# Will this change to a Trainium2 kernel pass its check?

The kernel runs 3 model parts in a row (nemotron, olmoe, olmo) on the 8 cores of one Trainium2 chip. It is written with Tile and Bass and kept as a source tree under src/, which a build step joins into one file. The check builds it, runs it in the instruction-level simulator with the race detector on, and compares the outputs with a reference. The source before the change passes.

## The change

~~~diff
--- /dev/null
+++ b/src/common/gains.py
@@ -0,0 +1,32 @@
+from src.common.arena import Buf
+from src.common.types import BF16, F32, P
+class Gains:
+    def __init__(self, vectors):
+        self.at, rows = {}, 0
+        for name, length in vectors:
+            self.at[name] = (rows, length // P)
+            rows += length // P
+        assert rows <= P
+        self.rows = rows
+    def plan(self, first, last):
+        return [
+            Buf("gain_rows", (self.rows, P), BF16, first, first),
+            Buf("gain16", (P, self.rows), BF16, first, last),
+            Buf("gain32", (P, self.rows), F32, first, last),
+        ]
+    def load(self, p):
+        for name, (row, n) in self.at.items():
+            p.nc.scalar.dma_start(out=p.arena["gain_rows"][row : row + n, :], in_=p.ins[name][:].rearrange("(j p) -> j p", p=P))
+    def build(self, p, bank):
+        nc, a = p.nc, p.arena
+        ps = a.psum(bank, (P, self.rows), BF16, "gains")
+        nc.tensor.transpose(ps[:], a["gain_rows"][:], a["ident"][: self.rows, : self.rows])
+        nc.vector.tensor_copy(a["gain16"][:], ps[:])
+        nc.vector.tensor_copy(a["gain32"][:], ps[:])
+    def f32(self, p, name):
+        row, n = self.at[name]
+        return p.arena["gain32"][:, row : row + n]
+    def bf16(self, p, name):
+        row, n = self.at[name]
+        return p.arena["gain16"][:, row : row + n]
+
--- a/src/common/program.py
+++ b/src/common/program.py
@@ -8,5 +8,6 @@
     arena: object
     stream: object
     filler: object
+    gains: object
     cols: object = None
 
--- a/src/nemotron/config.py
+++ b/src/nemotron/config.py
@@ -22,6 +22,7 @@
     "nemotron_w_up": (None, ALL),
     "nemotron_w_down": (ALL, None),
 }
+GAINS = [("nemotron_g_a", D), ("nemotron_b_a", D), ("nemotron_g_m", COLS), ("nemotron_b_m", COLS)]
 @dataclass(frozen=True)
 class Block:
     tag: str
--- a/src/nemotron/out_proj.py
+++ b/src/nemotron/out_proj.py
@@ -4,13 +4,14 @@
 def run(p, b, banks):
     nc, a, w, t = p.nc, p.arena, p.stream, b.tag
     mix = a[f"n_mixall{t}"][:].rearrange("p r (h t) -> p (r h) t", h=c.HEADS)
+    gain = p.gains.f32(p, "nemotron_g_m")
     u, sq = a[f"n_u{t}"], a[f"n_sq{t}"]
     ug = a[f"n_ug{t}"][:].rearrange("p (i t) -> p i t", i=c.TILES)
     for i in range(c.TILES):
         ps = a.psum(banks[i % 2], (P, b.n), F32, "y")
         matmul.chain(nc, ps[:], ((w["n_wo"][:, j, P * i : P * (i + 1)], mix[:, j]) for j in range(c.CH)))
         nc.vector.tensor_tensor(u[:, i], ps[:], a[f"n_xc{t}"][:, i], ALU.add)
-        nc.vector.tensor_scalar(ug[:, i, : b.n], u[:, i], a["n_gm"][:, i : i + 1], None, ALU.mult)
+        nc.vector.tensor_scalar(ug[:, i, : b.n], u[:, i], gain[:, i : i + 1], None, ALU.mult)
         nc.scalar.activation(sq[:, i], u[:, i], ACT.Square)
     st = a.psum(banks[2], (1, 2, b.n), F32, "st")
     for k, x in enumerate((u, sq)):
--- a/src/nemotron/plan.py
+++ b/src/nemotron/plan.py
@@ -40,10 +40,6 @@
     ]
     return [Buf(f"n_{name}{t}", shape, dtype, first, last.get(end_at, end_at)) for name, shape, dtype, first, end_at in table]
 BUFS = [
-    Buf("n_gb16", (P, 2 * c.CH), BF16, "n_norm", "n_norm"),
-    Buf("n_gb", (P, 2 * c.CH), F32, "n_norm", "n_norm"),
-    Buf("n_gm16", (P, 2 * c.TILES), BF16, "n_norm", "n_norm"),
-    Buf("n_gm", (P, c.TILES), F32, "n_norm", "n_out"),
     Buf("n_rope", (P, 2, 2, 64), BF16, "n_norm", "n_norm"),
     Buf("n_cos", (64, c.T), BF16, "n_norm", "n_attn"),
     Buf("n_sin", (64, c.T), BF16, "n_norm", "n_attn"),
--- a/src/nemotron/prenorm.py
+++ b/src/nemotron/prenorm.py
@@ -6,21 +6,15 @@
     x = ins["nemotron_x"]
     for k in range(3):
         nc.sync.dma_start(out=a["n_xA"][:, 1024 * k : 1024 * (k + 1)], in_=x[: c.A.n, 1024 * k : 1024 * (k + 1)])
-    vec = lambda name: ins[name][:].rearrange("(j p) -> p j", p=P)
-    for k, name in enumerate(("nemotron_g_a", "nemotron_b_a")):
-        nc.scalar.dma_start(out=a["n_gb16"][:, c.CH * k : c.CH * (k + 1)], in_=vec(name), allow_slow_non_contiguous=True)
-    for k, name in enumerate(("nemotron_g_m", "nemotron_b_m")):
-        nc.scalar.dma_start(out=a["n_gm16"][:, c.TILES * k : c.TILES * (k + 1)], in_=vec(name), allow_slow_non_contiguous=True)
     rope.load(p, ins["nemotron_cos"], ins["nemotron_sin"], c.T, c.ROPE_HALF, a["n_rope"][:])
     nc.sync.dma_start(out=a["n_xB"][:], in_=x[c.B.at :, :])
     for b in c.BLOCKS:
         nc.gpsimd.dma_start(out=a[f"n_own{b.tag}"][:], in_=x[b.at : b.at + b.n, p.cols(c.COLS)])
 def gains(p):
     nc, a = p.nc, p.arena
-    nc.vector.tensor_copy(a["n_gb"][:], a["n_gb16"][:])
-    nc.vector.tensor_copy(a["n_gm"][:], a["n_gm16"][:, : c.TILES])
     ug = a["n_ugA"][:].rearrange("p (i t) -> p i t", i=c.TILES)
-    nc.vector.tensor_copy(ug[:, :, c.A.n :], a["n_gm16"][:].rearrange("p (k i) -> p i k", k=2))
+    for k, name in enumerate(("nemotron_g_m", "nemotron_b_m")):
+        nc.vector.tensor_copy(ug[:, :, c.A.n + k], p.gains.bf16(p, name))
 def normalize(p, b):
     nc, x, stat = p.nc, p.arena[f"n_x{b.tag}"], p.arena[f"n_stat{b.tag}"]
     six = stat[:, 0:36].rearrange("p (n s) -> p n s", s=6)
@@ -39,7 +33,7 @@
             nc.tensor.transpose(ps[:, j], x[:, P * (k + j) : P * (k + j + 1)], a["ident"][: b.n, : b.n])
         for j in range(per):
             i = k + j
-            gain, bias = a["n_gb"][:, i : i + 1], a["n_gb"][:, c.CH + i : c.CH + i + 1]
+            gain, bias = (p.gains.f32(p, name)[:, i : i + 1] for name in ("nemotron_g_a", "nemotron_b_a"))
             if i % 2 == 0:
                 nc.vector.tensor_scalar(h[:, i], ps[:, j], gain, bias, ALU.mult, ALU.add)
             else:
--- a/src/olmo/config.py
+++ b/src/olmo/config.py
@@ -13,6 +13,7 @@
 SCALE = 0.088388348
 GROUP = 8
 ALL = ("core_a", "core_b", "hbm")
+GAINS = [("olmo_g_qn", COLS), ("olmo_g_kn", COLS), ("olmo_g_a2", D), ("olmo_g_m2", D)]
 SPEC = {
     "olmo_w_q": (None, ALL),
     "olmo_w_k": (None, ALL),
--- a/src/olmo/constants.py
+++ b/src/olmo/constants.py
@@ -1,24 +1,16 @@
 from src.common.types import ALU, BF16, F32, P
-from src.olmo import config as c
 def load(p):
     nc, a, ins = p.nc, p.arena, p.ins
-    at = 0
-    for name, n in (("g_qn", 2), ("g_kn", 2), ("g_a2", c.CH), ("g_m2", c.CH)):
-        src = ins[f"olmo_{name}"][:].rearrange("(i p) -> p i", p=P)
-        nc.scalar.dma_start(out=a["o_g16"][:, at : at + n], in_=src, allow_slow_non_contiguous=True)
-        at += n
     for k, name in enumerate(("cos", "sin")):
         for h in range(2):
             nc.scalar.dma_start(out=a["o_rc"][:, P * k + 64 * h : P * k + 64 * (h + 1)], in_=ins[f"olmo_{name}"][:, :])
 def run(p, bank):
     nc, a = p.nc, p.arena
-    n = 4 + 2 * c.CH
-    nc.vector.tensor_copy(a["o_gain"][:, :n], a["o_g16"][:, :n])
     raw = a["o_rc"]
     ps = a.psum(bank, (P, 2), F32, "rc")
     for k in range(2):
         nc.tensor.matmul(ps[:, k : k + 1], raw[:, P * k : P * (k + 1)], a["ones"][:1, :1], start=True, stop=True)
-    nc.vector.tensor_copy(a["o_gain"][:, 40:42], ps[:])
-    nc.vector.tensor_scalar(a["o_rot"][:], a["turn64"][:], a["o_gain"][:, 41:42], None, ALU.mult)
-    nc.vector.scalar_tensor_tensor(a["o_rot"][:], a["ident"][:], a["o_gain"][:, 40:41], a["o_rot"][:], ALU.mult, ALU.add)
+    nc.vector.tensor_copy(a["o_turn"][:], ps[:])
+    nc.vector.tensor_scalar(a["o_rot"][:], a["turn64"][:], a["o_turn"][:, 1:2], None, ALU.mult)
+    nc.vector.scalar_tensor_tensor(a["o_rot"][:], a["ident"][:], a["o_turn"][:, 0:1], a["o_rot"][:], ALU.mult, ALU.add)
 
--- a/src/olmo/finish.py
+++ b/src/olmo/finish.py
@@ -10,7 +10,7 @@
         for r in range(8):
             nc.tensor.matmul(ps[:], a["ident"][:], a["o_recv"][:, r, n * k : n * (k + 1)], start=r == 0, stop=r == 7)
         nc.vector.tensor_copy(a["o_ff"][:, half * k : half * (k + 1)].rearrange("p i b -> p (i b)"), ps[:])
-    out_proj.add_normed(p, a["o_fin"], a["o_ff"][:], a["o_x"][:], "o_fsq", "o_fr", 4 + c.CH)
+    out_proj.add_normed(p, a["o_fin"], a["o_ff"][:], a["o_x"][:], "o_fsq", "o_fr", "olmo_g_m2")
     for k in range(2):
         ps = a.psum(4 + k, (c.B, half, P), BF16, "fT")
         for i in range(half):
--- a/src/olmo/out_proj.py
+++ b/src/olmo/out_proj.py
@@ -12,7 +12,7 @@
     exchange.gather(p.tc, (a["o_yall"][:], a["o_y"][:], exchange.SLOTS))
     y = a["o_yall"][:].rearrange("p r (i b) -> p (r i) b", i=c.TILES)
     x2 = a["x2"][:].rearrange("p r (i t) -> p (r i) t", i=c.TILES)
-    add_normed(p, a["o_x"], y, x2, "o_ysq", "o_r", 4)
+    add_normed(p, a["o_x"], y, x2, "o_ysq", "o_r", "olmo_g_a2")
     nc.vector.tensor_copy(a["o_x16"][:], a["o_x"][:])
 def add_normed(p, out, y, x, sq, r, gain):
     nc, a = p.nc, p.arena
@@ -22,7 +22,7 @@
     for j in range(c.CH):
         nc.tensor.matmul(ss[:], a["ones"][:], a[sq][:, j], start=j == 0, stop=j == c.CH - 1)
     norms.rsqrt(p, a[r][:], ss[:], 1.0 / c.D, c.EPS)
-    g = a["o_gain"][:, gain : gain + c.CH].unsqueeze(2).to_broadcast(wide)
+    g = p.gains.f32(p, gain).unsqueeze(2).to_broadcast(wide)
     nc.vector.tensor_tensor(out[:], y, a[r][:].unsqueeze(1).to_broadcast(wide), ALU.mult)
     nc.vector.tensor_tensor(out[:], out[:], g, ALU.mult)
     nc.vector.tensor_tensor(out[:], out[:], x, ALU.add)
--- a/src/olmo/plan.py
+++ b/src/olmo/plan.py
@@ -4,8 +4,7 @@
 STAGES = ["o_cache", "o_qkv", "o_attn", "o_out", "o_up", "o_down", "o_end"]
 def bufs(begin, cache):
     return [
-        Buf("o_g16", (P, 64), BF16, begin, "o_end"),
-        Buf("o_gain", (P, 64), F32, begin, "o_end"),
+        Buf("o_turn", (P, 2), F32, begin, "e_norm"),
         Buf("o_rot", (P, P), BF16, begin, "o_qkv"),
         Buf("o_rc", (1, 4 * P), BF16, begin, "e_norm"),
         Buf("o_kT", (P, c.PAIRS, 2, P), BF16, cache, "o_attn"),
--- a/src/olmo/qkv.py
+++ b/src/olmo/qkv.py
@@ -18,7 +18,8 @@
     nc.vector.tensor_copy(a["o_st"][:], st[:].unsqueeze(2).to_broadcast((1, 2, c.HEADS, c.B)))
     exchange.gather(p.tc, (a["o_stall"][:], a["o_st"][:].rearrange("o k h b -> o (k h b)"), exchange.ROWS))
     for i in range(4):
-        nc.vector.tensor_scalar(a["o_qg"][:, i], raw[:, i], a["o_gain"][:, i : i + 1], None, ALU.mult)
+        g = p.gains.f32(p, "olmo_g_qn" if i < 2 else "olmo_g_kn")[:, i % 2 : i % 2 + 1]
+        nc.vector.tensor_scalar(a["o_qg"][:, i], raw[:, i], g, None, ALU.mult)
     rot = a.psum(2, (P, 2, c.PAIRS), F32, "rot")
     nc.tensor.matmul(rot[:].rearrange("p k j -> p (k j)"), a["o_rot"][:], a["o_qg"][:].rearrange("p i b -> p (i b)"), start=True, stop=True)
     nc.vector.tensor_copy(a["o_qk"][:], rot[:])
--- a/src/olmoe/config.py
+++ b/src/olmoe/config.py
@@ -11,6 +11,7 @@
 SCALE = 0.088388348
 HALF = 64
 ALL = ("core_a", "core_b", "hbm")
+GAINS = [("olmoe_g_a", D), ("olmoe_g_qn", COLS), ("olmoe_g_kn", COLS), ("olmoe_g_m", COLS)]
 SPEC = {
     "olmoe_w_q": (None, ALL),
     "olmoe_w_k": (None, ALL),
--- a/src/olmoe/out_proj.py
+++ b/src/olmoe/out_proj.py
@@ -11,7 +11,7 @@
     x, ug = a["e_x"], a["e_ug"][:].rearrange("p (i t) -> p i t", i=c.TILES)
     nc.vector.tensor_tensor(x[:], ps[:], x[:], ALU.add)
     for i in range(c.TILES):
-        nc.vector.tensor_scalar(ug[:, i], x[:, i], a["e_gain"][:, 4 + i : 5 + i], None, ALU.mult)
+        nc.vector.tensor_scalar(ug[:, i], x[:, i], p.gains.f32(p, "olmoe_g_m")[:, i : i + 1], None, ALU.mult)
     sq = a["e_sq2"]
     nc.scalar.activation(sq[:], x[:], ACT.Square)
     st = a.psum(1, (1, c.T), F32, "st")
--- a/src/olmoe/plan.py
+++ b/src/olmoe/plan.py
@@ -4,8 +4,6 @@
 STAGES = ["e_norm", "e_qkv", "e_attn", "e_out", "e_up", "e_down", "e_hand"]
 def bufs(begin):
     return [
-        Buf("e_g16", (P, 64), BF16, begin, "e_out"),
-        Buf("e_gain", (P, 8), F32, begin, "e_out"),
         Buf("e_rope", (P, 2, 1, P), BF16, begin, "e_norm"),
         Buf("e_cos", (P, c.T), BF16, begin, "e_attn"),
         Buf("e_sin", (P, c.T), BF16, begin, "e_attn"),
--- a/src/olmoe/prenorm.py
+++ b/src/olmoe/prenorm.py
@@ -3,16 +3,10 @@
 from src.olmoe import config as c
 def load(p):
     nc, a, ins = p.nc, p.arena, p.ins
-    g = a["e_g16"]
-    nc.scalar.dma_start(out=g[:, 0 : c.CH], in_=ins["olmoe_g_a"][:].rearrange("(j p) -> p j", p=P), allow_slow_non_contiguous=True)
-    for k, name in enumerate(("g_qn", "g_kn", "g_m")):
-        own = ins[f"olmoe_{name}"][:].rearrange("(i p) -> p i", p=P)
-        nc.scalar.dma_start(out=g[:, c.CH + 2 * k : c.CH + 2 * k + 2], in_=own, allow_slow_non_contiguous=True)
     nc.scalar.dma_start(out=a["e_gates"][:], in_=ins["olmoe_gates"][:, :])
     rope.load(p, ins["olmoe_cos"], ins["olmoe_sin"], c.T, c.HALF, a["e_rope"][:])
 def constants(p, banks):
     nc, a = p.nc, p.arena
-    nc.vector.tensor_copy(a["e_gain"][:, 0:6], a["e_g16"][:, c.CH : c.CH + 6])
     rope.build(p, c.T, c.HALF, a["e_rope"][:], a["e_cos"][:], a["e_sin"][:], banks[0])
     ps = a.psum(banks[1], (P, c.EXPERTS, c.T), F32, "gateb")
     for e in range(c.EXPERTS):
@@ -24,7 +18,7 @@
     nc, a = p.nc, p.arena
     for k in range(0, c.CH, 4):
         wide = (P, 4, c.T)
-        g = a["e_g16"][:, k : k + 4].unsqueeze(2).to_broadcast(wide)
+        g = p.gains.bf16(p, "olmoe_g_a")[:, k : k + 4].unsqueeze(2).to_broadcast(wide)
         nc.vector.tensor_tensor(a["e_xg"][:, k : k + 4], x1[:, k : k + 4], g, ALU.mult)
         nc.scalar.activation(a["e_sq"][:, k : k + 4], x1[:, k : k + 4], ACT.Square)
     sb = a.psum(6, (P, c.T), F32, "ssb")
--- a/src/olmoe/qkv.py
+++ b/src/olmoe/qkv.py
@@ -19,7 +19,8 @@
     matmul.chain(nc, v[:], ((x[:, j], w["e_wv"][:, j]) for j in range(c.CH)))
     nc.vector.tensor_scalar(a["e_v"][:], v[:], a["e_rstdt"][:], None, ALU.mult)
     for i in range(4):
-        nc.vector.tensor_scalar(a["e_qg"][:, i], a["e_raw4"][:, i], a["e_gain"][:, i : i + 1], None, ALU.mult)
+        g = p.gains.f32(p, "olmoe_g_qn" if i < 2 else "olmoe_g_kn")[:, i % 2 : i % 2 + 1]
+        nc.vector.tensor_scalar(a["e_qg"][:, i], a["e_raw4"][:, i], g, None, ALU.mult)
     rope.turn(p, a["e_qg"][:], a["e_qr"][:], 4, c.T, c.HALF, a["e_cos"][:], a["e_sin"][:], a["e_qt"][:], (3,))
     w.done("e_wq", "e_wk", "e_wv")
 
--- a/src/schedule.py
+++ b/src/schedule.py
@@ -2,6 +2,7 @@
 from src.common import consts
 from src.common.arena import Arena, Buf
 from src.common.filler import Filler
+from src.common.gains import Gains
 from src.common.program import Program
 from src.common.stream import Stream
 from src.common.types import ACT, BF16, P
@@ -12,15 +13,19 @@
 from src.nemotron import plan as n_plan
 from src.nemotron import prenorm as n_prenorm
 from src.nemotron import qkv as n_qkv
+from src.nemotron import config as n_config
 from src.nemotron.config import A, B
 from src.olmo import attention as o_attention
-from src.olmo import cache, constants
+from src.olmo import cache
+from src.olmo import config as o_config
+from src.olmo import constants
 from src.olmo import ffn as o_ffn
 from src.olmo import finish
 from src.olmo import out_proj as o_out
 from src.olmo import plan as o_plan
 from src.olmo import qkv as o_qkv
 from src.olmoe import attention as e_attention
+from src.olmoe import config as e_config
 from src.olmoe import experts
 from src.olmoe import handover as e_handover
 from src.olmoe import out_proj as e_out
@@ -48,10 +53,12 @@
     o_plan.rest_loads(p)
 def nemotron(p):
     n_prenorm.load(p)
-    p.stream.pump()
+    p.gains.load(p)
     e_prenorm.load(p)
     constants.load(p)
+    p.stream.pump()
     consts.build(p.nc, p.arena)
+    p.gains.build(p, 4)
     n_prenorm.gains(p)
     n_prenorm.normalize(p, A)
     n_prenorm.turn(p, A, (5, 6, 7))
@@ -125,9 +132,10 @@
 def run(tc, stack, ins, outs):
     nc = tc.nc
     first, last = STAGES[0], STAGES[-1]
-    bufs = consts.plan(first, last) + n_plan.BUFS + e_plan.bufs("n_norm") + o_plan.bufs("n_norm", "e_hand") + SHARED
+    gains = Gains(n_config.GAINS + e_config.GAINS + o_config.GAINS)
+    bufs = consts.plan(first, last) + gains.plan(first, last) + n_plan.BUFS + e_plan.bufs("n_norm") + o_plan.bufs("n_norm", "e_hand") + SHARED
     arena = Arena(tc, stack, bufs, STAGES)
-    p = Program(tc, nc, ins, outs, arena, Stream(nc, arena), Filler())
+    p = Program(tc, nc, ins, outs, arena, Stream(nc, arena), Filler(), gains)
     print("arena", arena.top, "ring", p.stream.size)
     pid = nc.gpsimd.partition_id()
     p.cols = lambda n: bass.ds(pid * n, n)
~~~

## Review

The change adds a shared Gains table with a transposing build on PSUM bank 4 and moves the stream pump after the gain loads. It touches nemotron() and run() in src/schedule.py. In what order does nemotron() call loads, pump, constants and the builds in the source before the change?

~~~text
$ cat -n src/schedule.py | sed -n '1,80p'
1	import concourse.bass as bass
2	from src.common import consts
3	from src.common.arena import Arena, Buf
4	from src.common.filler import Filler
5	from src.common.program import Program
6	from src.common.stream import Stream
7	from src.common.types import ACT, BF16, P
8	from src.nemotron import attention as n_attention
9	from src.nemotron import ffn as n_ffn
10	from src.nemotron import handover as n_handover
11	from src.nemotron import out_proj as n_out
12	from src.nemotron import plan as n_plan
13	from src.nemotron import prenorm as n_prenorm
14	from src.nemotron import qkv as n_qkv
15	from src.nemotron.config import A, B
16	from src.olmo import attention as o_attention
17	from src.olmo import cache, constants
18	from src.olmo import ffn as o_ffn
19	from src.olmo import finish
20	from src.olmo import out_proj as o_out
21	from src.olmo import plan as o_plan
22	from src.olmo import qkv as o_qkv
23	from src.olmoe import attention as e_attention
24	from src.olmoe import experts
25	from src.olmoe import handover as e_handover
26	from src.olmoe import out_proj as e_out
27	from src.olmoe import plan as e_plan
28	from src.olmoe import prenorm as e_prenorm
29	from src.olmoe import qkv as e_qkv
30	STAGES = n_plan.STAGES + e_plan.STAGES + o_plan.STAGES
31	SHARED = [
32	    Buf("x1", (P, 8, 3 * P), BF16, "n_hand", "e_out"),
33	    Buf("x2", (P, 8, 2 * 48), BF16, "e_hand", "o_out"),
34	]
35	def loads(p):
36	    n_plan.attention_loads(p)
37	    n_plan.ffn_loads(p)
38	    e_plan.attention_loads(p)
39	    for e in range(4):
40	        e_plan.up_loads(p, e)
41	    for e in range(4):
42	        e_plan.down_loads(p, e)
43	    for g in range(cache.GROUPS):
44	        o_plan.cache_load(p, "k", g)
45	    o_plan.qkv_loads(p)
46	    for g in range(cache.GROUPS):
47	        o_plan.cache_load(p, "v", g)
48	    o_plan.rest_loads(p)
49	def nemotron(p):
50	    n_prenorm.load(p)
51	    p.stream.pump()
52	    e_prenorm.load(p)
53	    constants.load(p)
54	    consts.build(p.nc, p.arena)
55	    n_prenorm.gains(p)
56	    n_prenorm.normalize(p, A)
57	    n_prenorm.turn(p, A, (5, 6, 7))
58	    qk, v = n_qkv.multiply(p, A, (0, 1))
59	    n_prenorm.normalize(p, B)
60	    n_prenorm.tables(p, 2)
61	    n_qkv.evacuate(p, A, qk, v)
62	    n_prenorm.turn(p, B, (5, 6, 7))
63	    n_qkv.rotate(p, A, 2)
64	    n_attention.scores(p, A, (None, 3))
65	    qk, v = n_qkv.multiply(p, B, (0, 1))
66	    n_qkv.release(p)
67	    n_attention.weights(p, A)
68	    n_attention.mix(p, A, (4, None, 5))
69	    n_qkv.evacuate(p, B, qk, v)
70	    n_qkv.rotate(p, B, 2)
71	    n_attention.scores(p, B, (3, 6))
72	    n_attention.weights(p, B)
73	    n_prenorm.own_slice(p, A, 7)
74	    n_attention.mix(p, B, (4, 0, 1))
75	    n_prenorm.own_slice(p, B, 7)
76	    n_out.run(p, A, (2, 3, 5))
77	    n_out.run(p, B, (4, 6, 7))
78	    p.stream.done("n_wo")
79	    tiles = n_ffn.up(p, A, (0, 1, 2))
80	    n_ffn.statistics(p, A, 3)
~~~

The Gains plan adds three buffers to the arena, two of them (gain16 and gain32) for the whole program and gain_rows for the first stage. How does src/common/arena.py place buffers, and what does it do on PSUM banks?

~~~text
$ cat -n src/common/arena.py | sed -n '1,80p'
1	from dataclasses import dataclass
2	from src.common.types import BANK, BYTES
3	USABLE = 207 * 1024
4	@dataclass(frozen=True)
5	class Buf:
6	    name: str
7	    shape: tuple
8	    dtype: object
9	    first: str
10	    last: str
11	    @property
12	    def nbytes(self):
13	        n = BYTES[self.dtype]
14	        for d in self.shape[1:]:
15	            n *= d
16	        return -(-n // 32) * 32
17	def solve(bufs, stages):
18	    at = {s: i for i, s in enumerate(stages)}
19	    placed, offsets = [], {}
20	    for b in sorted(bufs, key=lambda b: -b.nbytes):
21	        lo, hi = at[b.first], at[b.last]
22	        assert lo <= hi, b
23	        rivals = sorted((o, n) for o, n, l, h in placed if l <= hi and lo <= h)
24	        pos = 0
25	        for o, n in rivals:
26	            if pos + b.nbytes <= o:
27	                break
28	            pos = max(pos, o + n)
29	        placed.append((pos, b.nbytes, lo, hi))
30	        assert b.name not in offsets, b.name
31	        offsets[b.name] = pos
32	    return offsets, max(o + n for o, n, _, _ in placed)
33	class Arena:
34	    def __init__(self, tc, stack, bufs, stages):
35	        self.bufs = {b.name: b for b in bufs}
36	        self.offsets, self.top = solve(bufs, stages)
37	        self.pool = stack.enter_context(tc.sbuf_pool(name="arena", bufs=1))
38	        self.banks = stack.enter_context(tc.psum_pool(name="banks", bufs=1))
39	        self.tiles, self.count = {}, 0
40	    def __getitem__(self, name):
41	        if name not in self.tiles:
42	            b = self.bufs[name]
43	            self.tiles[name] = self.pool.tile(list(b.shape), b.dtype, name=name, offset=self.offsets[name])
44	        return self.tiles[name]
45	    def raw(self, shape, dtype, offset, name):
46	        return self.pool.tile(list(shape), dtype, name=name, offset=offset)
47	    def psum(self, bank, shape, dtype, name="ps"):
48	        assert 0 <= bank and bank * BANK < 8 * BANK
49	        self.count += 1
50	        return self.banks.tile(list(shape), dtype, name=f"{name}_{self.count}", offset=bank * BANK)
~~~

Those lines showed first-fit placement by size over stage intervals and PSUM tiles placed by bank. Hazards to decide: ring size and offsets, queue order around pump, row totals. What does the stream do with arena.top and its waits?

~~~text
$ cat -n src/common/stream.py | sed -n '1,47p'
1	from collections import deque
2	from src.common.arena import USABLE
3	from src.common.types import BYTES
4	RUN = 384
5	class Stream:
6	    def __init__(self, nc, arena):
7	        self.nc, self.arena = nc, arena
8	        self.base = -(-arena.top // 64) * 64
9	        self.size = USABLE - self.base
10	        self.pos = 0
11	        self.waiting = deque()
12	        self.live = {}
13	        self.tiles = {}
14	    def load(self, name, src, shape, dtype, parts=1):
15	        n = BYTES[dtype]
16	        for d in shape[1:]:
17	            n *= d
18	        n = -(-n // 64) * 64
19	        if self.pos + n > self.size:
20	            self.pos = 0
21	        assert n <= self.size, (name, n, self.size)
22	        self.waiting.append((name, src, shape, dtype, parts, self.pos, self.pos + n))
23	        self.pos += n
24	    def pump(self):
25	        while self.waiting:
26	            name, src, shape, dtype, parts, lo, hi = self.waiting[0]
27	            if any(lo < b and a < hi for a, b in self.live.values()):
28	                return
29	            self.waiting.popleft()
30	            self.live[name] = (lo, hi)
31	            t = self.tiles[name] = self.arena.raw(shape, dtype, self.base + lo, name)
32	            step = -(-shape[1] // parts)
33	            for a in range(0, shape[1], step):
34	                self._start(t[:, a : min(a + step, shape[1])], src[:, a : min(a + step, shape[1])])
35	    def _start(self, dst, src):
36	        row = src.shape[2]
37	        if src.shape[1] == 1 and row > RUN:
38	            n = max(d for d in range(64, RUN + 1) if row % d == 0)
39	            dst, src = (x[:, 0].rearrange("p (r n) -> p r n", n=n) for x in (dst, src))
40	        self.nc.sync.dma_start(out=dst, in_=src)
41	    def done(self, *names):
42	        for name in names:
43	            del self.live[name]
44	        self.pump()
45	    def __getitem__(self, name):
46	        assert name in self.live, f"{name} is not loaded"
47	        return self.tiles[name]
~~~

Those lines showed weights going to free ring ranges on the sync queue, with no wait of their own beyond the tile framework; ring base and size derive from arena.top. The ring hazard stays open. What lengths do D, COLS and CH have for nemotron, as the GAINS row totals and slices depend on them?

~~~text
$ cat -n src/nemotron/config.py | sed -n '1,36p'
1	from dataclasses import dataclass
2	T = 192
3	D = 3072
4	CH = D // 128
5	HEADS = 3
6	HD = 128
7	COLS = D // 8
8	TILES = COLS // 128
9	FF = 9216 // 8
10	FT = FF // 128
11	EPS = "eps5"
12	SCALE = 0.088388348
13	ROPE_HALF = 32
14	ALL = ("core_a", "core_b", "hbm")
15	SPEC = {
16	    "nemotron_w_q": (None, ALL),
17	    "nemotron_w_k": (None, ALL),
18	    "nemotron_w_v": (None, ALL),
19	    "nemotron_w_o": (None, ALL),
20	    "nemotron_g_m": (ALL,),
21	    "nemotron_b_m": (ALL,),
22	    "nemotron_w_up": (None, ALL),
23	    "nemotron_w_down": (ALL, None),
24	}
25	@dataclass(frozen=True)
26	class Block:
27	    tag: str
28	    at: int
29	    n: int
30	    stream: object
31	    @property
32	    def wide(self):
33	        return self.n + 2 if self.tag == "A" else self.n
34	A = Block("A", 0, 128, None)
35	B = Block("B", 128, 64, "b")
36	BLOCKS = (A, B)
~~~

Nemotron D of 3072 and COLS of 384 give 24 + 24 + 3 + 3 = 54 rows. Removing buffers also moves others. Which nemotron buffers exist, with what sizes and stage intervals?

~~~text
$ cat -n src/nemotron/plan.py | sed -n '1,73p'
1	from src.common.arena import Buf
2	from src.common.types import BF16, F32, P
3	from src.nemotron import config as c
4	STAGES = ["n_norm", "n_qkv", "n_attn", "n_out", "n_up", "n_down", "n_hand"]
5	LATE = "e_out"
6	def block_bufs(b):
7	    n, t = b.n, b.tag
8	    norm, qkv, attn, out, up, down, hand = STAGES
9	    end = hand if t == "A" else LATE
10	    last = {s: s if t == "A" else (STAGES + [LATE])[i + 1] for i, s in enumerate(STAGES)}
11	    table = [
12	        ("x", (n, c.D), BF16, norm, norm),
13	        ("stat", (n, 64), F32, norm, attn),
14	        ("own", (n, c.COLS), BF16, norm, attn),
15	        ("meanb", (P, n), F32, norm, end),
16	        ("xc", (P, c.TILES, n), F32, norm, out),
17	        ("h", (P, c.CH, n), BF16, norm, qkv),
18	        ("qk", (P, c.HEADS + 1, n), BF16, qkv, attn),
19	        ("turn", (64, c.HEADS + 1, n), F32, qkv, attn),
20	        ("v", (n, c.HD), BF16, qkv, attn),
21	        ("s", (n, c.HEADS, b.at + n), F32, attn, attn),
22	        ("p", (n, c.HEADS, b.at + n), BF16, attn, attn),
23	        ("sm", (n, 32), F32, attn, attn),
24	        ("pT", (P, c.HEADS, n), BF16, attn, attn),
25	        ("mix", (P, c.HEADS * n), BF16, attn, out),
26	        ("mixall", (P, 8, c.HEADS * n), BF16, attn, out),
27	        ("u", (P, c.TILES, n), F32, out, end),
28	        ("sq", (P, c.TILES, n), F32, out, out),
29	        ("ug", (P, c.TILES * b.wide), BF16, norm, up),
30	        ("ugall", (P, 8, c.TILES * b.wide), BF16, out, end),
31	        ("st", (1, 2 * n), F32, out, end),
32	        ("stall", (8, 2 * n), F32, out, end),
33	        ("mr", (P, 4, n), F32, up, end),
34	        ("tmp0", (P, 3, n), F32, up, end),
35	        ("tmp1", (P, 3, n), F32, up, end),
36	        ("hid", (P, c.FT, n), BF16, up, end),
37	        ("part", (P, 8, c.TILES * n), BF16, down, end),
38	        ("recv", (P, 8, c.TILES * n), BF16, down, end),
39	        ("y", (P, c.TILES * n), BF16, hand, end),
40	    ]
41	    return [Buf(f"n_{name}{t}", shape, dtype, first, last.get(end_at, end_at)) for name, shape, dtype, first, end_at in table]
42	BUFS = [
43	    Buf("n_gb16", (P, 2 * c.CH), BF16, "n_norm", "n_norm"),
44	    Buf("n_gb", (P, 2 * c.CH), F32, "n_norm", "n_norm"),
45	    Buf("n_gm16", (P, 2 * c.TILES), BF16, "n_norm", "n_norm"),
46	    Buf("n_gm", (P, c.TILES), F32, "n_norm", "n_out"),
47	    Buf("n_rope", (P, 2, 2, 64), BF16, "n_norm", "n_norm"),
48	    Buf("n_cos", (64, c.T), BF16, "n_norm", "n_attn"),
49	    Buf("n_sin", (64, c.T), BF16, "n_norm", "n_attn"),
50	    Buf("n_pTBB", (64, c.HEADS, 64), BF16, "n_attn", "n_out"),
51	    Buf("n_gw", (P, c.FT, 2), F32, "n_up", LATE),
52	    Buf("n_yallB", (P, 8, c.TILES * 64), BF16, "n_hand", LATE),
53	    Buf("n_out", (P, c.D // 2), BF16, "n_hand", LATE),
54	] + [x for b in c.BLOCKS for x in block_bufs(b)]
55	PARTS = 6
56	STEP = c.CH // PARTS
57	UP_STEP = 3
58	DOWN_ORDER = (6, 7, 8, 0, 1, 2, 3, 4, 5)
59	def attention_loads(p):
60	    s, ins = p.stream, p.ins
61	    for k in range(PARTS):
62	        for n, cols in (("q", c.COLS), ("k", c.HD), ("v", c.HD)):
63	            w = ins[f"nemotron_w_{n}"][:, :].rearrange("(j p) n -> p j n", p=P)
64	            s.load(f"n_w{n}{k}", w[:, STEP * k : STEP * (k + 1)], (P, STEP, cols), BF16)
65	    s.load("n_wo", ins["nemotron_w_o"][:, :].rearrange("(j p) n -> p j n", p=P), (P, c.CH, c.COLS), BF16, parts=3)
66	def ffn_loads(p):
67	    s, ins = p.stream, p.ins
68	    up = ins["nemotron_w_up"][:, :].rearrange("(j p) n -> p j n", p=P)
69	    for k in range(0, c.CH, UP_STEP):
70	        s.load(f"n_wup{k // UP_STEP}", up[:, k : k + UP_STEP, :], (P, UP_STEP, c.FF), BF16, parts=UP_STEP)
71	    down = ins["nemotron_w_down"][:, :].rearrange("(j p) n -> p j n", p=P)
72	    for k in DOWN_ORDER:
73	        s.load(f"n_wdn{k}", down[:, k : k + 1, :], (P, 1, c.D), BF16)
~~~

Which olmoe buffers exist, with what sizes and stage intervals?

~~~text
$ cat -n src/olmoe/plan.py | sed -n '1,62p'
1	from src.common.arena import Buf
2	from src.common.types import BF16, F32, P
3	from src.olmoe import config as c
4	STAGES = ["e_norm", "e_qkv", "e_attn", "e_out", "e_up", "e_down", "e_hand"]
5	def bufs(begin):
6	    return [
7	        Buf("e_g16", (P, 64), BF16, begin, "e_out"),
8	        Buf("e_gain", (P, 8), F32, begin, "e_out"),
9	        Buf("e_rope", (P, 2, 1, P), BF16, begin, "e_norm"),
10	        Buf("e_cos", (P, c.T), BF16, begin, "e_attn"),
11	        Buf("e_sin", (P, c.T), BF16, begin, "e_attn"),
12	        Buf("e_gates", (P, c.EXPERTS), BF16, begin, "e_norm"),
13	        Buf("e_gateb", (P, c.EXPERTS, c.T), F32, begin, "e_up"),
14	        Buf("e_xg", (P, c.CH, c.T), BF16, "e_norm", "e_qkv"),
15	        Buf("e_sq", (P, c.CH, c.T), BF16, "e_norm", "e_norm"),
16	        Buf("e_rstdb", (P, c.T), F32, "e_norm", "e_qkv"),
17	        Buf("e_rstdt", (P, 1), F32, "e_norm", "e_qkv"),
18	        Buf("e_raw4", (P, 4, c.T), F32, "e_qkv", "e_qkv"),
19	        Buf("e_sq4", (P, 4, c.T), F32, "e_qkv", "e_qkv"),
20	        Buf("e_st", (1, 2 * c.T), F32, "e_qkv", "e_attn"),
21	        Buf("e_stall", (8, 2 * c.T), F32, "e_qkv", "e_attn"),
22	        Buf("e_rqk", (P, 2, c.T), F32, "e_attn", "e_attn"),
23	        Buf("e_qg", (P, 4, c.T), BF16, "e_qkv", "e_attn"),
24	        Buf("e_qr", (P, 4, c.T), F32, "e_qkv", "e_attn"),
25	        Buf("e_qt", (P, 4, c.T), F32, "e_qkv", "e_attn"),
26	        Buf("e_qk", (P, 4, c.T), BF16, "e_attn", "e_attn"),
27	        Buf("e_v", (c.T, c.COLS), BF16, "e_qkv", "e_attn"),
28	        Buf("e_s", (c.T, c.HEADS, c.T), F32, "e_attn", "e_attn"),
29	        Buf("e_p", (c.T, c.HEADS, c.T), BF16, "e_attn", "e_attn"),
30	        Buf("e_pT", (c.T, c.HEADS, c.T), BF16, "e_attn", "e_attn"),
31	        Buf("e_sm", (P, 32), F32, "e_attn", "e_attn"),
32	        Buf("e_mix", (P, c.HEADS * c.T), BF16, "e_attn", "e_out"),
33	        Buf("e_mixall", (P, 8, c.HEADS * c.T), BF16, "e_attn", "e_out"),
34	        Buf("e_x", (P, c.TILES, c.T), F32, "e_norm", "e_hand"),
35	        Buf("e_ug", (P, c.TILES * c.T), BF16, "e_out", "e_up"),
36	        Buf("e_ugall", (P, 8, c.TILES * c.T), BF16, "e_out", "e_up"),
37	        Buf("e_sq2", (P, c.TILES, c.T), F32, "e_out", "e_out"),
38	        Buf("e_st2", (1, c.T), F32, "e_out", "e_up"),
39	        Buf("e_st2all", (8, c.T), F32, "e_out", "e_up"),
40	        Buf("e_r2", (P, 1 + c.EXPERTS, c.T), F32, "e_up", "e_up"),
41	        Buf("e_t0", (P, 2, c.FT, c.T), F32, "e_up", "e_up"),
42	        Buf("e_t1", (P, 2, c.FT, c.T), F32, "e_up", "e_up"),
43	        Buf("e_hid", (P, c.EXPERTS * c.FT, c.T), BF16, "e_up", "e_down"),
44	        Buf("e_part", (P, 8, c.TILES * c.T), BF16, "e_down", "e_hand"),
45	        Buf("e_recv", (P, 8, c.TILES * c.T), BF16, "e_down", "e_hand"),
46	        Buf("e_y", (P, c.TILES, c.T), BF16, "e_hand", "o_out"),
47	        Buf("e_yh", (P, c.TILES * 48), BF16, "e_hand", "e_hand"),
48	        Buf("e_yr", (P, c.TILES * 80), BF16, "e_hand", "o_attn"),
49	        Buf("e_yrall", (P, 8, c.TILES * 80), BF16, "e_hand", "o_attn"),
50	        Buf("e_out", (80, c.D), BF16, "e_hand", "o_attn"),
51	    ]
52	def attention_loads(p):
53	    for n in "qkvo":
54	        w = p.ins[f"olmoe_w_{n}"][:, :].rearrange("(j p) n -> p j n", p=P)
55	        p.stream.load(f"e_w{n}", w, (P, c.CH, c.COLS), BF16)
56	def up_loads(p, e):
57	    for n in ("gate", "up"):
58	        w = p.ins[f"olmoe_w_{n}"][e].rearrange("(j p) f -> p j f", p=P)
59	        p.stream.load(f"e_{n}{e}", w, (P, c.CH, c.FF), BF16, parts=2)
60	def down_loads(p, e):
61	    w = p.ins["olmoe_w_down"][e].rearrange("(k p) n -> p k n", p=P)
62	    p.stream.load(f"e_down{e}", w, (P, c.FT, c.D), BF16, parts=c.FT)
~~~

Which olmo buffers exist, with what sizes and stage intervals?

~~~text
$ cat -n src/olmo/plan.py | sed -n '1,59p'
1	from src.common.arena import Buf
2	from src.common.types import BF16, F32, P
3	from src.olmo import config as c
4	STAGES = ["o_cache", "o_qkv", "o_attn", "o_out", "o_up", "o_down", "o_end"]
5	def bufs(begin, cache):
6	    return [
7	        Buf("o_g16", (P, 64), BF16, begin, "o_end"),
8	        Buf("o_gain", (P, 64), F32, begin, "o_end"),
9	        Buf("o_rot", (P, P), BF16, begin, "o_qkv"),
10	        Buf("o_rc", (1, 4 * P), BF16, begin, "e_norm"),
11	        Buf("o_kT", (P, c.PAIRS, 2, P), BF16, cache, "o_attn"),
12	        Buf("o_raw", (P, 6, c.B), F32, "o_qkv", "o_attn"),
13	        Buf("o_sq", (P, 4, c.B), F32, "o_qkv", "o_qkv"),
14	        Buf("o_st", (1, 2, c.HEADS, c.B), F32, "o_qkv", "o_attn"),
15	        Buf("o_stall", (8, 2 * c.PAIRS), F32, "o_qkv", "o_attn"),
16	        Buf("o_qg", (P, 4, c.B), BF16, "o_qkv", "o_qkv"),
17	        Buf("o_qk", (P, 2, c.PAIRS), BF16, "o_qkv", "o_attn"),
18	        Buf("o_kq", (P, c.PAIRS), F32, "o_qkv", "o_attn"),
19	        Buf("o_sT", (P, 2, c.PAIRS), F32, "o_attn", "o_attn"),
20	        Buf("o_s", (c.PAIRS, 1, c.PAST + 1), F32, "o_attn", "o_attn"),
21	        Buf("o_sm", (c.PAIRS, 16), F32, "o_attn", "o_attn"),
22	        Buf("o_p", (c.PAIRS, 1, c.PAST + 1), BF16, "o_attn", "o_attn"),
23	        Buf("o_pT", (P, 2, c.PAIRS), BF16, "o_attn", "o_attn"),
24	        Buf("o_pn", (P, c.PAIRS), F32, "o_attn", "o_attn"),
25	        Buf("o_mix", (P, c.PAIRS), BF16, "o_attn", "o_out"),
26	        Buf("o_mixall", (P, 8, c.PAIRS), BF16, "o_attn", "o_out"),
27	        Buf("o_y", (P, c.TILES * c.B), BF16, "o_out", "o_out"),
28	        Buf("o_yall", (P, 8, c.TILES * c.B), BF16, "o_out", "o_out"),
29	        Buf("o_ysq", (P, c.CH, c.B), BF16, "o_out", "o_out"),
30	        Buf("o_r", (P, c.B), F32, "o_out", "o_out"),
31	        Buf("o_x", (P, c.CH, c.B), F32, "o_out", "o_end"),
32	        Buf("o_x16", (P, c.CH, c.B), BF16, "o_out", "o_up"),
33	        Buf("o_g", (P, c.FT, c.B), F32, "o_up", "o_up"),
34	        Buf("o_hid", (P, c.FT, c.B), BF16, "o_up", "o_down"),
35	        Buf("o_part", (P, c.CH * c.B), BF16, "o_down", "o_end"),
36	        Buf("o_recv", (P, 8, c.CH * c.B), BF16, "o_down", "o_end"),
37	        Buf("o_ff", (P, c.CH, c.B), F32, "o_end", "o_end"),
38	        Buf("o_fsq", (P, c.CH, c.B), BF16, "o_end", "o_end"),
39	        Buf("o_fr", (P, c.B), F32, "o_end", "o_end"),
40	        Buf("o_fin", (P, c.CH, c.B), BF16, "o_end", "o_end"),
41	        Buf("o_out", (c.B, c.D), BF16, "o_end", "o_end"),
42	    ]
43	def cache_load(p, what, g):
44	    src = p.ins[f"olmo_{what}_past"][c.GROUP * g : c.GROUP * (g + 1)].rearrange("b h (s c) e -> s (b h) (c e)", c=2)
45	    p.stream.load(f"o_{what}{g}", src, (P, c.GROUP * c.HEADS, 2 * P), BF16)
46	def qkv_loads(p):
47	    for n in "qkv":
48	        w = p.ins[f"olmo_w_{n}"][:, :].rearrange("(j p) n -> p j n", p=P)
49	        p.stream.load(f"o_w{n}", w, (P, c.CH, c.COLS), BF16)
50	def rest_loads(p):
51	    s, ins = p.stream, p.ins
52	    s.load("o_wo", ins["olmo_w_o"][:, :].rearrange("(j p) n -> p j n", p=P), (P, c.CH, c.COLS), BF16)
53	    for n in ("gate", "up"):
54	        w = ins[f"olmo_w_{n}"][:, :].rearrange("(j p) n -> p j n", p=P)
55	        for k in range(4):
56	            s.load(f"o_{n}{k}", w[:, 4 * k : 4 * k + 4], (P, 4, c.FF), BF16, parts=4)
57	    w = ins["olmo_w_down"][:, :].rearrange("(j p) n -> p j n", p=P)
58	    for k in range(4):
59	        s.load(f"o_down{k}", w[:, 2 * k : 2 * k + 2], (P, 2, c.D), BF16, parts=2)
~~~

Which constants of consts.py lie in the arena, and what does consts.build write before the gain transpose reads ident?

~~~text
$ cat -n src/common/consts.py | sed -n '1,32p'
1	from src.common.arena import Buf
2	from src.common.types import ALU, BF16, F32, P
3	MASKED = -1.0e30
4	def plan(first, last):
5	    return [
6	        Buf("ident", (P, P), BF16, first, last),
7	        Buf("ident32", (P, P), F32, first, last),
8	        Buf("ones", (P, P), BF16, first, last),
9	        Buf("ones32", (P, P), F32, first, last),
10	        Buf("causal", (P, P), F32, first, last),
11	        Buf("eps5", (P, 1), F32, first, last),
12	        Buf("eps6", (P, 1), F32, first, last),
13	        Buf("turn32", (64, 64), BF16, first, last),
14	        Buf("turn64", (P, P), BF16, first, last),
15	    ]
16	def _diagonal(nc, t, n, value, shift):
17	    nc.gpsimd.affine_select(out=t, in_=t, pattern=[[1, n]], compare_op=ALU.not_equal, fill=value, base=-shift, channel_multiplier=-1)
18	def build(nc, arena):
19	    for name in ("ident", "ident32"):
20	        nc.gpsimd.memset(arena[name][:], 0.0)
21	        _diagonal(nc, arena[name][:], P, 1.0, 0)
22	    nc.vector.memset(arena["ones"][:], 1.0)
23	    nc.vector.memset(arena["ones32"][:], 1.0)
24	    nc.vector.memset(arena["eps5"][:], 1e-5)
25	    nc.vector.memset(arena["eps6"][:], 1e-6)
26	    nc.gpsimd.memset(arena["causal"][:], 0.0)
27	    nc.gpsimd.affine_select(out=arena["causal"][:], in_=arena["causal"][:], pattern=[[-1, P]], compare_op=ALU.is_ge, fill=MASKED, base=0, channel_multiplier=1)
28	    for name, half in (("turn32", 32), ("turn64", 64)):
29	        t = arena[name]
30	        nc.gpsimd.memset(t[:], 0.0)
31	        _diagonal(nc, t[:], 2 * half, -1.0, -half)
32	        _diagonal(nc, t[:], 2 * half, 1.0, half)
~~~

arena.top must be worked out from the tables; consts.build writes ident before the transpose. Which D, COLS, T and EXPERTS does olmoe set for rows and sizes?

~~~text
$ cat -n src/olmoe/config.py | sed -n '1,26p'
1	T = 128
2	D = 2048
3	CH = D // 128
4	HEADS = 2
5	COLS = D // 8
6	TILES = COLS // 128
7	EXPERTS = 4
8	FF = 512
9	FT = FF // 128
10	EPS = "eps5"
11	SCALE = 0.088388348
12	HALF = 64
13	ALL = ("core_a", "core_b", "hbm")
14	SPEC = {
15	    "olmoe_w_q": (None, ALL),
16	    "olmoe_w_k": (None, ALL),
17	    "olmoe_w_v": (None, ALL),
18	    "olmoe_w_o": (None, ALL),
19	    "olmoe_g_qn": (ALL,),
20	    "olmoe_g_kn": (ALL,),
21	    "olmoe_g_m": (ALL,),
22	    "olmoe_w_gate": (ALL, None, None),
23	    "olmoe_w_up": (ALL, None, None),
24	    "olmoe_w_down": (ALL, None, None),
25	    "olmoe_gates": (None, ALL),
26	}
~~~

Which D, COLS, B and PAIRS does olmo set for rows and sizes?

~~~text
$ cat -n src/olmo/config.py | sed -n '1,28p'
1	B = 48
2	D = 2048
3	CH = D // 128
4	HEADS = 2
5	HD = 128
6	PAIRS = HEADS * B
7	PAST = 256
8	COLS = D // 8
9	TILES = COLS // 128
10	FF = 8192 // 8
11	FT = FF // 128
12	EPS = "eps6"
13	SCALE = 0.088388348
14	GROUP = 8
15	ALL = ("core_a", "core_b", "hbm")
16	SPEC = {
17	    "olmo_w_q": (None, ALL),
18	    "olmo_w_k": (None, ALL),
19	    "olmo_w_v": (None, ALL),
20	    "olmo_w_o": (None, ALL),
21	    "olmo_g_qn": (ALL,),
22	    "olmo_g_kn": (ALL,),
23	    "olmo_k_past": (None, ALL, None, None),
24	    "olmo_v_past": (None, ALL, None, None),
25	    "olmo_w_gate": (None, ALL),
26	    "olmo_w_up": (None, ALL),
27	    "olmo_w_down": (ALL, None),
28	}
~~~

Rows sum to 54 + (16 + 2 + 2 + 2) + (2 + 2 + 16 + 16) = 112, within 128. Which queue do the rope loads take, now that the olmoe one comes before the pump, and what do they write?

~~~text
$ cat -n src/common/rope.py | sed -n '1,29p'
1	from src.common.types import ALU, F32, P
2	def load(p, cos_src, sin_src, rows, half, raw):
3	    for k, src in enumerate((cos_src, sin_src)):
4	        for i, a in enumerate(range(0, rows, P)):
5	            n = min(P, rows - a)
6	            for h in range(2):
7	                p.nc.scalar.dma_start(out=raw[:n, k, i, h * half : (h + 1) * half], in_=src[a : a + n, :])
8	def build(p, rows, half, raw, cos_t, sin_t, bank):
9	    nc, arena = p.nc, p.arena
10	    ps = arena.psum(bank, (2 * half, 2, rows), raw.dtype, "rope_t")
11	    for k in range(2):
12	        for i, a in enumerate(range(0, rows, P)):
13	            n = min(P, rows - a)
14	            nc.tensor.transpose(ps[:, k, a : a + n], raw[:n, k, i], arena["ident"][:n, :n])
15	    nc.vector.tensor_copy(cos_t, ps[:, 0])
16	    nc.vector.tensor_copy(sin_t, ps[:, 1])
17	def turn(p, x, out, groups, width, half, cos_t, sin_t, tmp, banks):
18	    nc, arena = p.nc, p.arena
19	    mat = arena["turn32" if half == 32 else "turn64"]
20	    wide = (2 * half, groups, width)
21	    nc.vector.tensor_tensor(tmp, x, cos_t.unsqueeze(1).to_broadcast(wide), ALU.mult)
22	    per = max(1, 512 // width)
23	    for i, a in enumerate(range(0, groups, per)):
24	        b = min(a + per, groups)
25	        ps = arena.psum(banks[i % len(banks)], (2 * half, b - a, width), F32, "turned")
26	        nc.tensor.matmul(ps[:], mat[:], x[:, a:b], start=True, stop=True)
27	        part = (2 * half, b - a, width)
28	        nc.vector.tensor_tensor(out[:, a:b], ps[:], sin_t.unsqueeze(1).to_broadcast(part), ALU.mult)
29	        nc.vector.tensor_tensor(out[:, a:b], out[:, a:b], tmp[:, a:b], ALU.add)
~~~

Rope loads start on the scalar queue. Worked first-fit tops are 70720 before and 71008 after. The PSUM shape rules for transpose were not shown. Does the changed kernel pass the check?

## Verdict

1. The change loads twelve gain vectors as rows, transposes them once and reads slices. Rows: 54 + 22 + 36 = 112, within P = 128, and all 112 are written.
2. Order: before, Tile's waits joined each gain DMA to the instructions that read its tile, a copy or, for olmoe_g_a, the multiplication itself. Now the same tracking joins twelve DMAs to the transpose; ident is written earlier in consts.build (consts.py 19 to 21).
3. Memory: gain16 and gain32 live to the last stage; gain_rows and o_turn are used within their stages. First fit, worked by hand from the plans, gives 70720 bytes before, 71008 after, so the ring is 141248, then 140928.
4. Ring: the fullest positions are 135168 and 139264, the next requests end at 141312, 147456 or beyond. Both sizes wrap at the same loads, so stream.py 27 and 46 decide alike.
5. Queues: weights use sync (stream.py 40), gains and rope scalar (rope.py 7). The later pump precedes the first weight use.
6. Values: columns keep (j p) order; ug gets g_m, then b_m.
7. Open: transpose's shape checks were not read; rope.py 14 has a like BF16 form, which closes nothing. This weighs most, and likely passes.

Forecast: passes.

## The check

~~~text
tile_stack_nemotron_olmoe_olmo.py: 39 modules, 1353 lines
Relative error of output 0 in the simulator: 5.200e-03
Relative error of output 1 in the simulator: 5.927e-03
Relative error of output 2 in the simulator: 7.742e-03
1 passed
~~~

## What the pass rests on

The check passed, with the largest relative error 7.742e-03. The build shapes are thus accepted; the choice left to test is the interval of gain32, which olmo reads as late as add_normed in finish.run. What does the check report if the arena lets gain32 end with n_norm?

The interval of gain32, from the first to the last stage, keeps every later tile off its bytes, since nemotron, olmoe and olmo all read it. With n_norm as its last stage, solve likely places gain32 under n_yallB, near byte 27700. That tile's first write must wait for the last use of gain32, in finish.run, which stands later and depends on the earlier work. The scheduler should find the cycle and refuse the build.

~~~diff
--- a/src/common/gains.py
+++ b/src/common/gains.py
@@ -12,7 +12,7 @@
         return [
             Buf("gain_rows", (self.rows, P), BF16, first, first),
             Buf("gain16", (P, self.rows), BF16, first, last),
-            Buf("gain32", (P, self.rows), F32, first, last),
+            Buf("gain32", (P, self.rows), F32, first, first),
         ]
     def load(self, p):
         for name, (row, n) in self.at.items():
~~~

Deadlock is likely at the build: Tile's scheduler should report a tile waiting for the release of gain32, which lines of a later stage still read. The simulator should never run.

~~~text
tile_stack_nemotron_olmoe_olmo.py: 39 modules, 1353 lines
E   concourse.bass_interp.DeadlockException: Deadlock detected!
E   Tile ownT_21_749 (needed by I-750, InstMatmult from src/nemotron/prenorm.py:49) is waiting for a slot of tag 'offset=14336 bytes=2048 bufs=1 align_bytes=32' of pool 'banks' (bufs=1); all of that tag's slots are held by meanb_20_746.
E   Tile n_pB_734 (needed by I-742, InstTensorScalarPtr from src/common/softmax.py:11) is waiting for a slot of tag 'offset=23040 bytes=1152 bufs=1 align_bytes=32' of pool 'arena' (bufs=1); live tiles on the bytes of that tag's free slots: gain32_276.
E   Tile e_wk_995 (needed by I-996, InstDMACopy from src/common/stream.py:40) is waiting for a slot of tag 'offset=97216 bytes=8192 bufs=1 align_bytes=32' of pool 'arena' (bufs=1); live tiles on the bytes of that tag's free slots: n_wo_185.
E   If the tiles on a line above must be live at the same time, raise bufs= for their tag or give some of them another tag.
E   If tiles on the same bytes must be live at the same time, give one of them other bytes, for example with offset= or a larger ring window.
Core 0 deadlocked waiting for tile slot ownT_21_749 (space=PSUM, bytes=262144, tag=Some("offset=14336 bytes=2048 bufs=1 align_bytes=32_banks_98")) in I-750
Core 0 deadlocked waiting for tile slot n_pB_734 (space=SB, bytes=147456, tag=Some("offset=23040 bytes=1152 bufs=1 align_bytes=32_arena_95")) in I-742
Core 0 deadlocked waiting for tile slot e_wk_995 (space=SB, bytes=1048576, tag=Some("offset=97216 bytes=8192 bufs=1 align_bytes=32_arena_95")) in I-996
(cores stuck: [0]; every core's waits and its program are in check.log)
1 failed
~~~

## Why

The change passed with gain32 in src/common/gains.py planned from the first to the last stage, so solve in src/common/arena.py put no other planned buffer on its bytes. With the interval cut to n_norm, the build deadlocked: n_pB, at offset 23040, waited for a slot while gain32 was live on its bytes. n_pB belongs to nemotron's attention, whereas n_out.run, olmoe and finish.run read gain32 later. The message also lists ownT held by meanb and e_wk by n_wo, and the cut can move other buffers and the ring, so the runs do not isolate one wait.

In these runs, the build held where no tile first written before a gain tile's last read shared its bytes, and failed where n_pB shared those of gain32.

Read before the verdict: src/schedule.py:1-80, src/common/arena.py:1-80, src/common/stream.py:1-47, src/nemotron/config.py:1-36, src/nemotron/plan.py:1-73, src/olmoe/plan.py:1-62, src/olmo/plan.py:1-59, src/common/consts.py:1-32, src/olmoe/config.py:1-26, src/olmo/config.py:1-28, src/common/rope.py:1-29.
